# Will this change to a Trainium2 kernel pass its check?

The kernel runs 3 model parts in a row (mamba780, stable3, mt5d) on the 8 cores of one Trainium2 chip. It is written with Tile and Bass and kept as a source tree under src/, which a build step joins into one file. The check builds it, runs it in the instruction-level simulator with the race detector on, and compares the outputs with a reference. The source before the change passes.

## The change

~~~diff
--- /dev/null
+++ b/src/common/clock.py
@@ -0,0 +1,10 @@
+from src.common.arena import BF16
+COLUMNS = 256
+def warm(g, bank, count):
+    k, out = g.consts, g.arena.bank(bank)[:, :COLUMNS]
+    for _ in range(count):
+        g.nc.tensor.matmul(out, k.ident[:], k.ones32[:].bitcast(BF16), start=True, stop=True)
+    if count:
+        g.pe.up(g.nc.tensor.matmul(out, k.ident[:], k.ones32[:].bitcast(BF16), start=True, stop=True))
+        g.finished(k.ident, k.ones32, g.arena.pairs[bank // 2])
+
--- a/src/mamba780/finish.py
+++ b/src/mamba780/finish.py
@@ -2,10 +2,10 @@
 from src.common.arena import F32
 from src.mamba780 import config as c
 Act, Alu, Axis = mybir.ActivationFunctionType, mybir.AluOpType, mybir.AxisListType
-def finish(g, p):
+def finish(g, p, at):
     nc, k, pe, act, dve = g.nc, g.consts, g.pe, g.act, g.dve
     ps = g.arena.bank(0)[:, :c.OUT]
-    sq = dve.up(nc.vector.tensor_reduce(p.sq[:], p.every[:, :, c.OUT:].bitcast(F32).rearrange("p r c -> p (r c)"), Axis.X, Alu.add))
+    sq = at.arrived = dve.up(nc.vector.tensor_reduce(p.sq[:], p.every[:, :, c.OUT:].bitcast(F32).rearrange("p r c -> p (r c)"), Axis.X, Alu.add))
     nc.scalar.wait_ge(dve.sem, sq)
     log = act.up(nc.scalar.activation(p.sq_log[:], p.sq[:], Act.Ln, scale=1.0 / c.INNER, bias=k.eps5[:]))
     nc.scalar.wait_ge(act.sem, log)
--- a/src/mamba780/gate.py
+++ b/src/mamba780/gate.py
@@ -4,7 +4,7 @@
 def gate(g, p, at):
     nc, pe, act, dve = g.nc, g.pe, g.act, g.dve
     shape = [128, c.TILES, 128]
-    ps = g.arena.bank(5)[:, :c.OWN].rearrange("p (m t) -> p m t", m=c.TILES)
+    ps = g.arena.bank(3)[:, :c.OWN].rearrange("p (m t) -> p m t", m=c.TILES)
     nc.tensor.wait_ge(*at.w_z)
     for m in range(c.TILES):
         for kt in range(c.KT):
@@ -18,5 +18,5 @@
     sg = dve.up(nc.vector.scalar_tensor_tensor(p.sg[:], p.gate_tanh[:], 1.0, p.gate[:], Alu.add, Alu.mult))
     nc.vector.wait_ge(dve.sem, max(sg, at.vectors))
     at.sg = dve.up(nc.vector.tensor_tensor(p.sgo[:], p.sg[:], p.g_o.unsqueeze(2).to_broadcast(shape), Alu.mult))
-    g.finished(p.w_z, p.xt, p.gate, p.gate_tanh, p.sg, p.sgo, g.vectors.columns, p.rb, g.arena.pairs[2])
+    g.finished(p.w_z, p.xt, p.gate, p.gate_tanh, p.sg, p.sgo, g.vectors.columns, p.rb, g.arena.pairs[1])
 
--- a/src/mamba780/load.py
+++ b/src/mamba780/load.py
@@ -21,7 +21,7 @@
 def weights(g, p, ins, at, pid):
     u = ins["mamba780_w_u"].rearrange("(p k) c -> p k c", k=c.KT)
     at.w_pair = g.stream.load(p.w_pair, p.w_pair[:], u[:, :, c.INNER:])
+    at.w_z = g.stream.load(p.w_z, p.w_z[:], ins["mamba780_w_z"].rearrange("(p k) c -> p k c", k=c.KT))
     at.w_val = g.stream.load(p.w_val, p.w_val[:], u[:, :, bass.ds(pid * c.OWN, c.OWN)])
-    at.w_z = g.stream.load(p.w_z, p.w_z[:], ins["mamba780_w_z"].rearrange("(p k) c -> p k c", k=c.KT))
     at.w_o = g.stream.load(p.w_o, p.w_o[:], ins["mamba780_w_o"].rearrange("(j p) c -> p j c", p=128))
 
--- a/src/schedule.py
+++ b/src/schedule.py
@@ -2,6 +2,7 @@
 from concourse import mybir
 import concourse.bass as bass
 from src.common import consts
+from src.common.clock import warm
 from src.common.tables import EXP_TANH, LOG_EXP, switch
 from src.mamba780 import conv, decay, finish, gate, links, mix
 from src.mamba780 import load as m_load
@@ -28,48 +29,56 @@
         m_load.weights(g, m, ins, at, at.pid)
         at.rows = g.stream.vectors("rows", nc.sync, g.vectors.loads)
         g.stream.vectors("s_vectors", nc.sync, s_load.vectors(s, ins))
-        s_load.cache(g, s.k, ins["stable3_k_past"])
-        s_load.projections(g, s, ins)
+        s_load.cache(g, s.k[:3], ins["stable3_k_past"])
         switch(g, LOG_EXP)
         at.ready = consts.build(g)
         at.cleared = links.clear(g, m)
         masks.masks(g, s, at)
+        nc.tensor.wait_ge(g.pool.sem, at.ready["ones32"])
+        warm(g, 5, 14)
         conv.diagonals(g, m, at, range(3, 5), at.early, 7)
         m_norm.norm(g, m, at)
         decay.steps(g, m, at)
         switch(g, EXP_TANH)
         conv.diagonals(g, m, at, range(0, 3), at.late, 6)
         at.pair = conv.conv(g, m, at, m.w_pair, at.w_pair, (3, 2), (4, 5))
+        at.vectors = g.vectors.turn(g, at.rows, 7)
+        decay.fade(g, m, at)
+        gate.gate(g, m, at)
+        links.links(g, m, at)
         conv.skips(g, m, at)
-        decay.fade(g, m, at)
-        links.links(g, m, at)
         at.val = conv.conv(g, m, at, m.w_val, at.w_val, (0, 3), (6, 7))
         links.weighted(g, m, at)
-        at.vectors = g.vectors.turn(g, at.rows, 2)
-        gate.gate(g, m, at)
         mix.mix(g, m, at)
         mix.parts(g, m, at)
         switch(g, LOG_EXP)
     x.deal(m.every[:].bitcast(INT32), m.mine[:].bitcast(INT32), "R p S c -> S p R c")
     with g.section("turn a"):
-        turns.turn("ADADADADAD")
+        turns.turn("ADADAD", 0)
     with g.section("mamba out"):
-        finish.finish(g, m)
+        finish.finish(g, m, at)
+        nc.sync.wait_ge(g.dve.sem, at.arrived)
+        s_load.cache(g, s.k[:4], ins["stable3_k_past"], 3)
     x.gather(m.y0[:], m.y[:], "R p c -> S p R c")
     nc.gpsimd.dma_start(out=by_core(outs[0][:, :]), in_=m.y0[:])
     with g.section("turn b"):
-        turns.turn("ADADADADAD")
+        turns.turn("ADADAD", 2)
 def stable(g, m, s, t, at, x, ins, outs, turns):
     nc = g.nc
     with g.section("attention"):
         own = s_load.residual(g, s, m.y0, nc.gpsimd.partition_id())
         s_norm.stats(g, s, at, m.y0)
-        turns.turn("DA")
+        nc.sync.wait_ge(g.dve.sem, at.arrived)
+        turns.tickets = dict(enumerate(s_load.cache(g, s.k, ins["stable3_k_past"], 4), 8))
+        weights = s_load.projections(g, s, ins)
+        turns.turn("DA", 2)
         s_norm.norm(g, s, at, m.y0)
-        turns.turn("ADA")
-        project.project(g, s, at, range(0, 2))
-        turns.turn("DADAD")
-        project.project(g, s, at, range(2, 5))
+        turns.turn("ADADADAD", 2)
+        project.project(g, s, at, range(0, 1), weights)
+        turns.turn("DADA", 0)
+        project.project(g, s, at, range(1, 3), weights)
+        turns.turn("DADA", 0)
+        project.project(g, s, at, range(3, 5), weights)
         v_loads = s_load.cache(g, s.v[:5], ins["stable3_v_past"])
         nc.sync.wait_ge(g.pe.sem, at.h_read)
         s_load.head_weights(g, s, ins, at.pid)
@@ -77,13 +86,25 @@
         nc.sync.wait_ge(g.dve.sem, at.h)
         v_loads += s_load.cache(g, s.v, ins["stable3_v_past"], 5)
         values.clear(g, s, at)
-        project.keep_values(g, s, at)
-        project.turn(g, s, at)
+        project.turn(g, s, at, 0)
         queries.queries(g, s, at)
+        project.turn(g, s, at, 1)
+        project.product(g, s, at)
         softmax.new_scores(g, s, at)
+        scored = []
         for n in range(sc.THIRDS):
+            if n == 2:
+                scores.rows(g, s, at, 0, scored[0])
             scores.scores(g, s, at, turns, n)
-            softmax.softmax(g, s, at, n)
+            scored.append(at.scored)
+        softmax.powers(g, s, at, 0)
+        scores.rows(g, s, at, 1, scored[1])
+        softmax.weights(g, s, at, 0)
+        softmax.powers(g, s, at, 1)
+        scores.rows(g, s, at, 2, scored[2])
+        softmax.weights(g, s, at, 1)
+        softmax.powers(g, s, at, 2)
+        softmax.weights(g, s, at, 2)
         for n in range(sc.THIRDS):
             values.values(g, s, at, v_loads, n)
         values.new_weights(g, s, at)
@@ -117,9 +138,6 @@
         own_attention.scores(g, t, at)
         own_attention.mix(g, t, at)
     x.gather(every1, t.mix[:], "R p t -> S p R t")
-    with g.section("rest out"):
-        out.out(g, s, s.y_rest, s.x_rest, s.wo_rest, 2, sc.REST_OUT)
-    x.gather(t.rests[:], s.y_rest[:], "R p c -> S p R c")
     with g.section("cross attention"):
         halves = add_out.add_out(g, t, at, t.every1, t.wo, t.x, t.x1)
         t_norm.norm(g, t, at, t.x1, 1, halves)
@@ -134,6 +152,9 @@
         cross_attention.softmax(g, t, at)
         cross_attention.mix(g, t, at)
     x.gather(every2, t.cmix[:], "R p t -> S p R t")
+    with g.section("rest out"):
+        out.out(g, s, s.y_rest, s.x_rest, s.wo_rest, 2, sc.REST_OUT)
+    x.gather(t.rests[:], s.y_rest[:], "R p c -> S p R c")
     with g.section("forward"):
         halves = add_out.add_out(g, t, at, t.every2, t.wco, t.x1, t.x2)
         for half in halves:
@@ -154,7 +175,7 @@
     x.gather(t.last[:], t.y[:], "R p c -> S p R c")
     nc.sync.dma_start(out=by_core(outs[2][:, :]), in_=t.last[:])
 def run(g, m, s, t, x, ins, outs):
-    at = SimpleNamespace(pb={}, st={}, diag={})
+    at = SimpleNamespace(pb={}, st={}, diag={}, powers={})
     m.g_o = g.vectors.add(ins["mamba780_g_o"])
     t.gains = [g.vectors.add(ins["mt5d_" + name]) for name in ("g_a", "g_c", "g_m")]
     turns = keys.Keys(g, s)
--- a/src/stable3/keys.py
+++ b/src/stable3/keys.py
@@ -1,9 +1,11 @@
 from src.common.arena import BF16
+from src.common.clock import warm
 from src.stable3 import config as c
 class Keys:
     def __init__(self, g, p):
         self.g, self.p, self.count, self.free, self.turned, self.open = g, p, 0, [None, None], {}, None
-    def turn(self, engines):
+        self.tickets = {}
+    def turn(self, engines, warm_bank=None):
         g = self.g
         nc, pe, act, dve = g.nc, g.pe, g.act, g.dve
         if self.open is not g.open:
@@ -12,6 +14,9 @@
         for letter in engines:
             tile, at = self.p.k[self.count // c.TURNS], self.count % c.TURNS
             flat = tile[:, 1024 * at:1024 * at + 1024]
+            for load in {0: (2 * (self.count // c.TURNS),), 2: (2 * (self.count // c.TURNS) + 1,)}.get(at, ()):
+                if load in self.tickets:
+                    nc.tensor.wait_ge(*self.tickets[load])
             side = self.count % 2
             ps = g.arena.bank(6 + side, BF16)
             if self.free[side]:
@@ -19,6 +24,8 @@
             for i in range(8):
                 last = nc.tensor.transpose(ps[:, 128 * i:128 * i + 128], flat[:, 128 * i:128 * i + 128], g.consts.ident[:])
             done = pe.up(last)
+            if warm_bank is not None:
+                warm(g, warm_bank, 2)
             count, engine, copy = (act, nc.scalar, nc.scalar.copy) if letter == "A" else (dve, nc.vector, nc.vector.tensor_copy)
             engine.wait_ge(pe.sem, done)
             self.free[side] = self.turned[letter] = count.sem, count.up(copy(flat, ps))
--- a/src/stable3/load.py
+++ b/src/stable3/load.py
@@ -9,10 +9,13 @@
             loads.append((p.turn, p.turn[:, i, c.ROT * s:c.ROT * (s + 1)], get(name)[0:1, :].to_broadcast([c.B, c.ROT])))
     return loads
 def projections(g, p, ins):
+    tickets = []
     for i, tile in enumerate(p.w):
+        tickets.append([])
         for j, name in enumerate(("w_q", "w_k", "w_v")):
             rows = ins["stable3_" + name].rearrange("(p k) c -> p k c", k=c.KT)[:, c.GROUP * i:c.GROUP * (i + 1), :]
-            g.stream.load(tile, tile[:, j], rows)
+            tickets[i].append(g.stream.load(tile, tile[:, j], rows))
+    return tickets
 def cache(g, tiles, source, start=0):
     tickets = []
     for first in range(c.IN_TILE * start, c.IN_TILE * len(tiles), c.IN_LOAD):
--- a/src/stable3/norm.py
+++ b/src/stable3/norm.py
@@ -7,7 +7,7 @@
     x = y0[:].rearrange("p r c -> p (r c)")
     at.sin = pool.up(nc.gpsimd.tensor_scalar(p.turn[:, 1, :c.ROT], p.turn[:, 1, :c.ROT], -1.0, None, Alu.mult))
     at.gain = pool.up(nc.gpsimd.tensor_copy(p.gain[:], p.gb[:]))
-    sums = dve.up(nc.vector.tensor_reduce(p.sums[:], x.rearrange("p (i c) -> p i c", i=3), Axis.X, Alu.add))
+    sums = at.arrived = dve.up(nc.vector.tensor_reduce(p.sums[:], x.rearrange("p (i c) -> p i c", i=3), Axis.X, Alu.add))
     nc.vector.wait_ge(dve.sem, sums)
     mean = dve.up(nc.vector.scalar_tensor_tensor(p.sums[:], p.sums[:], 1.0, p.weights[:], Alu.mult, Alu.mult, accum_out=p.mean[:]))
     nc.scalar.wait_ge(dve.sem, mean)
@@ -29,7 +29,7 @@
     nc.tensor.wait_ge(dve.sem, at.h)
     nc.vector.wait_ge(pool.sem, at.gain)
     nc.scalar.wait_ge(pool.sem, at.gain)
-    for bank, tiles in ((0, range(0, 7)), (1, range(7, 13)), (5, range(13, c.KT))):
+    for bank, tiles in ((0, range(0, 6)), (1, range(6, 14)), (5, range(14, c.KT))):
         ps = g.arena.bank(bank, BF16)
         for i, kt in enumerate(tiles):
             turned = nc.tensor.transpose(ps[:, 128 * i:128 * i + 128], p.h[:, kt::c.KT], k.ident[:])
--- a/src/stable3/plan.py
+++ b/src/stable3/plan.py
@@ -17,8 +17,8 @@
             ("gb", [128, 2, c.KT], BF16), ("gain", [128, 2, c.KT], F32), ("turn", [c.B, 2, 2 * c.ROT], BF16),
             ("sums", [128, 3], F32), ("weights", [128, 3], F32), ("mean", [128, 1], F32), ("sq", [128, 2], F32), ("var", [128, 1], F32),
             ("log", [128, 1], F32), ("rstd", [128, 1], F32),
-            ("ht", [128, c.KT, c.B], BF16), ("qk", [c.B, 2, c.HEADS, c.HEAD], F32), ("swap", [c.B, 2, c.HEADS, 2, c.ROT], F32),
-            ("q", [c.B, c.OWN], BF16), ("v_new", [c.B, c.OWN], BF16), ("s_new", [c.B, c.HEADS], F32),
+            ("ht", [128, c.KT, c.B], BF16), ("qk", [c.B, 2, c.OWN], BF16), ("straight", [c.B, 2, c.HEADS, 2 * c.ROT], F32), ("swap", [c.B, 2, c.HEADS, 2, c.ROT], F32),
+            ("v_new", [c.B, c.OWN], BF16), ("s_new", [c.B, c.HEADS], F32),
             ("qt", [c.HEAD, c.B, c.HEADS], BF16), ("shift", [c.HEAD, 320], BF16),
             ("new", [128, c.THIRDS], F32), ("top", [128, c.THIRDS], F32), ("shift_by", [128, c.THIRDS], F32), ("total", [128, c.THIRDS], F32),
             ("p_new", [128, c.THIRDS], F32), ("inverse", [128, c.THIRDS], F32),
--- a/src/stable3/project.py
+++ b/src/stable3/project.py
@@ -1,47 +1,48 @@
 from concourse import mybir
 from src.stable3 import config as c
 Act, Alu, Axis = mybir.ActivationFunctionType, mybir.AluOpType, mybir.AxisListType
-def project(g, p, at, groups):
+def project(g, p, at, groups, tickets):
     nc, pe, act, dve = g.nc, g.pe, g.act, g.dve
     if 0 in groups:
         nc.tensor.wait_ge(dve.sem, at.ht_dve)
         nc.tensor.wait_ge(act.sem, at.ht_act)
     for kt in range(c.GROUP * groups.start, c.GROUP * groups.stop):
+        if kt % c.GROUP == 0:
+            for ticket in tickets[kt // c.GROUP]:
+                nc.tensor.wait_ge(*ticket)
         tile = p.w[kt // c.GROUP]
         for i in range(3):
             last = nc.tensor.matmul(g.arena.bank(2 + i)[:c.B, :c.OWN], p.ht[:, kt, :], tile[:, i, kt % c.GROUP, :],
                                     start=kt == 0, stop=kt == c.KT - 1)
     at.qkv = pe.up(last)
     g.finished(p.ht, *p.w[groups.start:groups.stop], *g.arena.pairs[1:3])
-def keep_values(g, p, at):
-    nc, pe, act = g.nc, g.pe, g.act
+def turn(g, p, at, i):
+    nc, pe, act, dve = g.nc, g.pe, g.act, g.dve
+    ps = g.arena.bank(2 + i)[:c.B, :c.OWN].rearrange("p (h e) -> p h e", h=c.HEADS)
+    out = p.qk[:, i].rearrange("p (h e) -> p h e", h=c.HEADS)
+    nc.vector.wait_ge(pe.sem, at.qkv)
+    nc.vector.wait_ge(g.pool.sem, at.sin)
+    shape = [c.B, c.HEADS, 2 * c.ROT]
+    dve.up(nc.vector.tensor_tensor(p.straight[:, i], ps[:, :, :2 * c.ROT], p.turn[:, 0, :].unsqueeze(1).to_broadcast(shape), Alu.mult))
+    for s in range(2):
+        sin = p.turn[:, 1, c.ROT * s:c.ROT * (s + 1)].unsqueeze(1).to_broadcast([c.B, c.HEADS, c.ROT])
+        crossed = dve.up(nc.vector.tensor_tensor(p.swap[:, i, :, s, :], ps[:, :, c.ROT * (1 - s):c.ROT * (2 - s)], sin, Alu.mult))
+    plain = dve.up(nc.vector.tensor_copy(out[:, :, 2 * c.ROT:], ps[:, :, 2 * c.ROT:]))
+    nc.vector.wait_ge(dve.sem, crossed)
+    at.turned = dve.up(nc.vector.tensor_tensor(out[:, :, :2 * c.ROT], p.straight[:, i], p.swap[:, i].rearrange("p h s r -> p h (s r)"), Alu.add))
+    g.finished(p.qk, p.turn, p.straight, p.swap, g.arena.pairs[1])
+def product(g, p, at):
+    nc, pe, act, dve = g.nc, g.pe, g.act, g.dve
     nc.scalar.wait_ge(pe.sem, at.qkv)
     act.up(nc.scalar.copy(p.v_new[:], g.arena.bank(4)[:c.B, :c.OWN]))
-    g.finished(p.v_new, g.arena.pairs[2])
-def turn(g, p, at):
-    nc, pe, act, dve = g.nc, g.pe, g.act, g.dve
-    both = g.arena.pairs[1][:c.B].rearrange("p (s x) -> p s x", s=2)[:, :, :c.OWN].rearrange("p s (h e) -> p s h e", h=c.HEADS)
-    nc.vector.wait_ge(pe.sem, at.qkv)
-    shape = [c.B, 2, c.HEADS, 2 * c.ROT]
-    straight = dve.up(nc.vector.tensor_tensor(p.qk[:, :, :, :2 * c.ROT], both[:, :, :, :2 * c.ROT], p.turn[:, 0, :].unsqueeze(1).unsqueeze(1).to_broadcast(shape), Alu.mult))
-    nc.vector.wait_ge(g.pool.sem, at.sin)
-    for s in range(2):
-        other = both[:, :, :, c.ROT * (1 - s):c.ROT * (2 - s)]
-        sin = p.turn[:, 1, c.ROT * s:c.ROT * (s + 1)].unsqueeze(1).unsqueeze(1).to_broadcast([c.B, 2, c.HEADS, c.ROT])
-        crossed = dve.up(nc.vector.tensor_tensor(p.swap[:, :, :, s, :], other, sin, Alu.mult))
-    plain = dve.up(nc.vector.tensor_copy(p.qk[:, :, :, 2 * c.ROT:], both[:, :, :, 2 * c.ROT:]))
-    nc.vector.wait_ge(dve.sem, crossed)
-    turned = p.qk[:, :, :, :2 * c.ROT]
-    added = dve.up(nc.vector.tensor_tensor(turned, turned, p.swap[:].rearrange("p i h s r -> p i h (s r)"), Alu.add))
-    nc.vector.wait_ge(dve.sem, added)
-    at.q = dve.up(nc.vector.tensor_copy(p.q[:], p.qk[:, 0].rearrange("p h e -> p (h e)")))
-    product = dve.up(nc.vector.tensor_tensor(p.product[:], p.qk[:, 0], p.qk[:, 1], Alu.mult))
-    nc.vector.wait_ge(dve.sem, product)
+    nc.vector.wait_ge(dve.sem, at.turned)
+    both = dve.up(nc.vector.tensor_tensor(p.product[:].rearrange("p h e -> p (h e)"), p.qk[:, 0], p.qk[:, 1], Alu.mult))
+    nc.vector.wait_ge(dve.sem, both)
     summed = dve.up(nc.vector.tensor_reduce(p.s_new[:], p.product[:], Axis.X, Alu.add))
     nc.vector.wait_ge(dve.sem, summed)
     shape = [c.B, 2, 16, 2]
     new = p.s_new[:].rearrange("p (a l) -> p a l", a=2).unsqueeze(2).to_broadcast(shape)
     for q in range(2):
         at.s_spread = dve.up(nc.vector.tensor_tensor(p.s_spread[:, q], p.by_seq[:, q].unsqueeze(1).unsqueeze(3).to_broadcast(shape), new, Alu.mult))
-    g.finished(p.qk, p.turn, p.swap, p.q, p.product, p.s_new, p.s_spread, p.by_seq, g.arena.pairs[1])
+    g.finished(p.v_new, p.qk, p.product, p.s_new, p.s_spread, p.by_seq, g.arena.pairs[2])
 
--- a/src/stable3/queries.py
+++ b/src/stable3/queries.py
@@ -3,9 +3,9 @@
 def queries(g, p, at):
     nc, k, pe, act, dve = g.nc, g.consts, g.pe, g.act, g.dve
     ps = g.arena.bank(5, BF16)[:c.HEAD, :c.HEADS * c.B]
-    nc.tensor.wait_ge(dve.sem, at.q)
+    nc.tensor.wait_ge(dve.sem, at.turned)
     for h in range(c.HEADS):
-        last = nc.tensor.transpose(ps[:, c.B * h:c.B * h + c.B], p.q[:, c.HEAD * h:c.HEAD * h + c.HEAD], k.ident[:c.B, :c.B])
+        last = nc.tensor.transpose(ps[:, c.B * h:c.B * h + c.B], p.qk[:, 0, c.HEAD * h:c.HEAD * h + c.HEAD], k.ident[:c.B, :c.B])
     done = pe.up(last)
     nc.vector.wait_ge(pe.sem, done)
     qt = dve.up(nc.vector.tensor_copy(p.qt[:], ps.rearrange("p (h b) -> p b h", h=c.HEADS)))
@@ -21,5 +21,5 @@
         engine.wait_ge(pe.sem, done)
         free[side] = count.sem, count.up(copy(p.qb[:, i].rearrange("p m x -> p (m x)"), out))
     at.qb = free
-    g.finished(p.q, p.qt, p.shift, p.qb, k.ident, g.arena.pairs[0], g.arena.pairs[2])
+    g.finished(p.qk, p.qt, p.shift, p.qb, k.ident, g.arena.pairs[0], g.arena.pairs[2])
 
--- a/src/stable3/scores.py
+++ b/src/stable3/scores.py
@@ -17,10 +17,14 @@
                                     start=(i % 8, j) == (0, 0), stop=(i % 8, j) == (7, 4), skip_group_check=True)
             done += count
     at.scored = pe.up(last)
-    nc.vector.wait_ge(pe.sem, at.scored)
+    g.finished(p.qb, *p.k[2 * n:2 * n + 2], banks)
+def rows(g, p, at, n, scored):
+    nc, pe, dve = g.nc, g.pe, g.dve
+    banks = g.arena.pairs[(1, 0, 1)[n]]
+    nc.vector.wait_ge(pe.sem, scored)
     for quarter in range(4):
         quad = slice(32 * quarter, 32 * quarter + 32)
         src = banks[quad, :].rearrange("p (i s x l) -> p x s i l", s=c.LOW, x=4, l=2)[:, quarter]
         at.st[n] = dve.up(nc.vector.transpose(p.st[quad, n, :], src))
-    g.finished(p.qb, p.st, *p.k[2 * n:2 * n + 2], banks)
+    g.finished(p.st, banks)
 
--- a/src/stable3/softmax.py
+++ b/src/stable3/softmax.py
@@ -11,8 +11,8 @@
     nc.scalar.wait_ge(pe.sem, done)
     at.new = act.up(nc.scalar.copy(p.new[:], ps))
     g.finished(p.s_spread, p.third, p.new, p.by_side, p.mask, g.arena.pairs[0])
-def softmax(g, p, at, n):
-    nc, act, dve, pool = g.nc, g.act, g.dve, g.pool
+def powers(g, p, at, n):
+    nc, act, dve = g.nc, g.act, g.dve
     one = slice(n, n + 1)
     nc.vector.wait_ge(dve.sem, max(at.st[n], at.mask))
     nc.vector.wait_ge(act.sem, at.new)
@@ -22,8 +22,12 @@
     shift = dve.up(nc.vector.tensor_scalar(p.shift_by[:, one], p.top[:, one], -c.SCALE, None, Alu.mult))
     nc.scalar.wait_ge(dve.sem, shift)
     act.up(nc.scalar.activation(p.e[:, n, :], p.st[:, n, :], Act.Exp, bias=p.shift_by[:, one], scale=c.SCALE, accum_out=p.total[:, one]))
-    powers = act.up(nc.scalar.activation(p.p_new[:, one], p.new[:, one], Act.Exp, bias=p.shift_by[:, one], scale=c.SCALE))
-    nc.vector.wait_ge(act.sem, powers)
+    at.powers[n] = act.up(nc.scalar.activation(p.p_new[:, one], p.new[:, one], Act.Exp, bias=p.shift_by[:, one], scale=c.SCALE))
+    g.finished(p.top, p.st, p.mask, p.shift_by, p.e, p.total, p.p_new, p.new)
+def weights(g, p, at, n):
+    nc, act, dve, pool = g.nc, g.act, g.dve, g.pool
+    one = slice(n, n + 1)
+    nc.vector.wait_ge(act.sem, at.powers[n])
     total = dve.up(nc.vector.tensor_tensor(p.total[:, one], p.total[:, one], p.p_new[:, one], Alu.add))
     nc.vector.wait_ge(dve.sem, total)
     inverse = dve.up(nc.vector.reciprocal(p.inverse[:, one], p.total[:, one]))
@@ -35,5 +39,5 @@
     for quarter in range(4):
         quad = slice(32 * quarter, 32 * quarter + 32)
         at.pb[n] = dve.up(nc.vector.transpose(p.pb[quad, n, :, :, 2 * quarter:2 * quarter + 2], p.p[quad, n, :].rearrange("p (s x) -> p s x", s=c.LOW)))
-    g.finished(p.top, p.st, p.mask, p.shift_by, p.e, p.total, p.p_new, p.inverse, p.p, p.pb, p.new)
+    g.finished(p.e, p.total, p.p_new, p.inverse, p.p, p.pb)
 
~~~

## Review

The diff reorders calls in src/schedule.py, moves gate from bank 5 to bank 3, and adds warm matmuls. This read of src/schedule.py asks which calls stand around those moves in the old order and how sections are opened.

~~~text
$ cat -n src/schedule.py | sed -n '1,80p'
1	from types import SimpleNamespace
2	from concourse import mybir
3	import concourse.bass as bass
4	from src.common import consts
5	from src.common.tables import EXP_TANH, LOG_EXP, switch
6	from src.mamba780 import conv, decay, finish, gate, links, mix
7	from src.mamba780 import load as m_load
8	from src.mamba780 import norm as m_norm
9	from src.mt5d import add_out, cross_attention, forward, own_attention, prepare, source
10	from src.mt5d import load as t_load
11	from src.mt5d import norm as t_norm
12	from src.stable3 import config as sc
13	from src.stable3 import keys, masks, out, project, queries, scores, softmax, values
14	from src.stable3 import load as s_load
15	from src.stable3 import norm as s_norm
16	Engine = mybir.EngineType
17	ORDERED = {Engine.PE, Engine.Activation, Engine.DVE, Engine.Pool}
18	INT32 = mybir.dt.int32
19	def by_core(columns):
20	    return columns.rearrange("t (r c) -> t r c", r=8)
21	def mamba(g, m, s, at, x, ins, outs, turns):
22	    nc = g.nc
23	    with g.section("mamba in"):
24	        at.x = g.stream.vectors("m_x", nc.scalar, [(m.x, m.x[:], ins["mamba780_x"][:, :])])
25	        at.early = g.stream.vectors("m_early", nc.scalar, m_load.early(m, ins))
26	        at.pid = nc.sync.partition_id()
27	        at.late = g.stream.vectors("m_late", nc.sync, m_load.late(m, ins, at.pid))
28	        m_load.weights(g, m, ins, at, at.pid)
29	        at.rows = g.stream.vectors("rows", nc.sync, g.vectors.loads)
30	        g.stream.vectors("s_vectors", nc.sync, s_load.vectors(s, ins))
31	        s_load.cache(g, s.k, ins["stable3_k_past"])
32	        s_load.projections(g, s, ins)
33	        switch(g, LOG_EXP)
34	        at.ready = consts.build(g)
35	        at.cleared = links.clear(g, m)
36	        masks.masks(g, s, at)
37	        conv.diagonals(g, m, at, range(3, 5), at.early, 7)
38	        m_norm.norm(g, m, at)
39	        decay.steps(g, m, at)
40	        switch(g, EXP_TANH)
41	        conv.diagonals(g, m, at, range(0, 3), at.late, 6)
42	        at.pair = conv.conv(g, m, at, m.w_pair, at.w_pair, (3, 2), (4, 5))
43	        conv.skips(g, m, at)
44	        decay.fade(g, m, at)
45	        links.links(g, m, at)
46	        at.val = conv.conv(g, m, at, m.w_val, at.w_val, (0, 3), (6, 7))
47	        links.weighted(g, m, at)
48	        at.vectors = g.vectors.turn(g, at.rows, 2)
49	        gate.gate(g, m, at)
50	        mix.mix(g, m, at)
51	        mix.parts(g, m, at)
52	        switch(g, LOG_EXP)
53	    x.deal(m.every[:].bitcast(INT32), m.mine[:].bitcast(INT32), "R p S c -> S p R c")
54	    with g.section("turn a"):
55	        turns.turn("ADADADADAD")
56	    with g.section("mamba out"):
57	        finish.finish(g, m)
58	    x.gather(m.y0[:], m.y[:], "R p c -> S p R c")
59	    nc.gpsimd.dma_start(out=by_core(outs[0][:, :]), in_=m.y0[:])
60	    with g.section("turn b"):
61	        turns.turn("ADADADADAD")
62	def stable(g, m, s, t, at, x, ins, outs, turns):
63	    nc = g.nc
64	    with g.section("attention"):
65	        own = s_load.residual(g, s, m.y0, nc.gpsimd.partition_id())
66	        s_norm.stats(g, s, at, m.y0)
67	        turns.turn("DA")
68	        s_norm.norm(g, s, at, m.y0)
69	        turns.turn("ADA")
70	        project.project(g, s, at, range(0, 2))
71	        turns.turn("DADAD")
72	        project.project(g, s, at, range(2, 5))
73	        v_loads = s_load.cache(g, s.v[:5], ins["stable3_v_past"])
74	        nc.sync.wait_ge(g.pe.sem, at.h_read)
75	        s_load.head_weights(g, s, ins, at.pid)
76	        nc.sync.wait_ge(*own)
77	        nc.sync.wait_ge(g.dve.sem, at.h)
78	        v_loads += s_load.cache(g, s.v, ins["stable3_v_past"], 5)
79	        values.clear(g, s, at)
80	        project.keep_values(g, s, at)
~~~

Lines 42 to 49 showed gate last, after skips, links and the value convolution; the change puts it before them, in bank 3, after conv.conv for w_pair with the tuples (3, 2) and (4, 5), with vectors.turn and decay.fade between. This read asks which banks conv, skips and diagonals use and which waits guard them.

~~~text
$ cat -n src/mamba780/conv.py | sed -n '1,75p'
1	from concourse import mybir
2	from src.common.arena import BF16
3	from src.mamba780 import config as c
4	Act, Alu = mybir.ActivationFunctionType, mybir.AluOpType
5	def diagonals(g, p, at, tiles, ticket, bank):
6	    nc, k, pe, act, dve = g.nc, g.consts, g.pe, g.act, g.dve
7	    tp = g.arena.bank(bank, BF16)
8	    nc.tensor.wait_ge(g.pool.sem, at.ready["ident"])
9	    nc.tensor.wait_ge(*ticket)
10	    for m in tiles:
11	        last = nc.tensor.transpose(tp[:, c.TAPS * m:c.TAPS * m + c.TAPS], p.taps[:, 128 * m:128 * m + 128], k.ident[:c.TAPS, :c.TAPS])
12	    done = pe.up(last)
13	    span = slice(c.TAPS * tiles.start, c.TAPS * tiles.stop)
14	    nc.vector.wait_ge(pe.sem, done)
15	    taps = dve.up(nc.vector.tensor_scalar(p.taps_t[:, span], tp[:, span], 0.5, None, Alu.mult))
16	    (nc.vector if tiles.start else nc.scalar).wait_ge(dve.sem, taps)
17	    for m in tiles:
18	        for j in range(c.TAPS):
19	            tap, out = p.taps_t[:, c.TAPS * m + j:c.TAPS * m + j + 1], p.tap_diag[:, m, j, :]
20	            if tiles.start:
21	                at.diag[m] = dve.sem, dve.up(nc.vector.tensor_scalar(out, k.ident[:], tap, None, Alu.mult))
22	            else:
23	                at.diag[m] = act.sem, act.up(nc.scalar.activation(out, k.ident[:], Act.Copy, scale=tap))
24	    g.finished(p.taps, p.taps_t, p.tap_diag, k.ident, g.arena.pairs[bank // 2])
25	def skips(g, p, at):
26	    nc, k, dve = g.nc, g.consts, g.dve
27	    nc.vector.wait_ge(*at.late)
28	    for h in range(c.HEADS):
29	        half = slice(64 * (h % 2), 64 * (h % 2) + 64)
30	        at.skip = dve.up(nc.vector.tensor_scalar(p.skip_diag[half, h // 2, :], k.ident[half, :], p.skip[half, h:h + 1], None, Alu.mult))
31	    g.finished(p.skip, p.skip_diag, k.ident)
32	def conv(g, p, at, weights, ready, tiles, banks):
33	    nc, pe, act, dve = g.nc, g.pe, g.act, g.dve
34	    first, n = tiles
35	    span = slice(first, first + n)
36	    ps = g.arena.bank(banks[0])[:, :128 * n].rearrange("p (m t) -> p m t", m=n)
37	    nc.tensor.wait_ge(*ready)
38	    for m in range(n):
39	        for kt in range(c.KT):
40	            last = nc.tensor.matmul(ps[:, m, :], weights[:, kt, 128 * m:128 * m + 128], p.xt[:, kt, :], start=kt == 0, stop=kt == c.KT - 1)
41	    done = pe.up(last)
42	    nc.vector.wait_ge(pe.sem, done)
43	    nc.vector.wait_ge(dve.sem, at.rb)
44	    wide = dve.up(nc.vector.tensor_tensor(p.wide[:, span, 3:], ps, p.rb[:].unsqueeze(1).to_broadcast([128, n, 128]), Alu.mult))
45	    nc.tensor.wait_ge(dve.sem, wide)
46	    nc.tensor.wait_ge(*at.diag[first + n - 1])
47	    nc.tensor.wait_ge(g.pool.sem, at.cleared)
48	    ps = g.arena.bank(banks[1])[:, :128 * n].rearrange("p (m t) -> p m t", m=n)
49	    for m in range(first, first + n):
50	        for j in range(c.TAPS):
51	            last = nc.tensor.matmul(ps[:, m - first, :], p.tap_diag[:, m, j, :], p.wide[:, m, j:j + 128], start=j == 0, stop=j == c.TAPS - 1)
52	    done = pe.up(last)
53	    nc.scalar.wait_ge(pe.sem, done)
54	    tanh = act.up(nc.scalar.activation(p.tanh[:, span, :], ps, Act.Tanh))
55	    nc.vector.wait_ge(act.sem, tanh)
56	    ready = dve.up(nc.vector.scalar_tensor_tensor(p.ut[:, span, :], p.tanh[:, span, :], 1.0, ps, Alu.add, Alu.mult))
57	    g.finished(p.ut, p.tanh, p.wide, p.tap_diag, p.rb, p.xt, weights, g.arena.pairs[banks[0] // 2], g.arena.pairs[banks[1] // 2])
58	    return ready
~~~

The diff shows gate writing its matmuls into bank 3 and finishing pair 1. This read of src/mamba780/gate.py asks which engines read bank 3 there and which waits stand before its first matmul.

~~~text
$ cat -n src/mamba780/gate.py | sed -n '1,30p'
1	from concourse import mybir
2	from src.mamba780 import config as c
3	Act, Alu = mybir.ActivationFunctionType, mybir.AluOpType
4	def gate(g, p, at):
5	    nc, pe, act, dve = g.nc, g.pe, g.act, g.dve
6	    shape = [128, c.TILES, 128]
7	    ps = g.arena.bank(5)[:, :c.OWN].rearrange("p (m t) -> p m t", m=c.TILES)
8	    nc.tensor.wait_ge(*at.w_z)
9	    for m in range(c.TILES):
10	        for kt in range(c.KT):
11	            last = nc.tensor.matmul(ps[:, m, :], p.w_z[:, kt, 128 * m:128 * m + 128], p.xt[:, kt, :], start=kt == 0, stop=kt == c.KT - 1)
12	    done = pe.up(last)
13	    nc.vector.wait_ge(pe.sem, done)
14	    half = dve.up(nc.vector.scalar_tensor_tensor(p.gate[:], ps, 0.5, p.rb[:].unsqueeze(1).to_broadcast(shape), Alu.mult, Alu.mult))
15	    nc.scalar.wait_ge(dve.sem, half)
16	    tanh = act.up(nc.scalar.activation(p.gate_tanh[:], p.gate[:], Act.Tanh))
17	    nc.vector.wait_ge(act.sem, tanh)
18	    sg = dve.up(nc.vector.scalar_tensor_tensor(p.sg[:], p.gate_tanh[:], 1.0, p.gate[:], Alu.add, Alu.mult))
19	    nc.vector.wait_ge(dve.sem, max(sg, at.vectors))
20	    at.sg = dve.up(nc.vector.tensor_tensor(p.sgo[:], p.sg[:], p.g_o.unsqueeze(2).to_broadcast(shape), Alu.mult))
21	    g.finished(p.w_z, p.xt, p.gate, p.gate_tanh, p.sg, p.sgo, g.vectors.columns, p.rb, g.arena.pairs[2])
~~~

The conv lines use banks 4, 5 for w_pair and 6, 7 for w_val, both with a PE wait on the DVE value wide; gate's DVE line 14 alone reads its bank. This grep follows the moved bank 3 and asks which other src lines name a bank or a pair.

~~~text
$ grep -rnE 'arena\.(bank|pairs)|vectors\.turn' src
src/stable3/norm.py:33:        ps = g.arena.bank(bank, BF16)
src/stable3/norm.py:44:    g.finished(y0, p.mean, p.h, p.rstd, p.gain, p.ht, k.ident, g.arena.pairs[0], g.arena.pairs[2])
src/stable3/queries.py:5:    ps = g.arena.bank(5, BF16)[:c.HEAD, :c.HEADS * c.B]
src/stable3/queries.py:16:        out = g.arena.bank(side)[:, :c.HEADS * c.B]
src/stable3/queries.py:24:    g.finished(p.q, p.qt, p.shift, p.qb, k.ident, g.arena.pairs[0], g.arena.pairs[2])
src/stable3/values.py:17:    ps = g.arena.bank(1)[:c.B, :c.HEADS]
src/stable3/values.py:22:    g.finished(p.p_spread, p.by_pair, p.p_new, p.by_head, p.new_diag, k.ident32, g.arena.pairs[0])
src/stable3/values.py:25:    mix = g.arena.bank(5)[:, :c.HEADS * c.B].rearrange("p (h b) -> p b h", h=c.HEADS)
src/stable3/values.py:38:    g.finished(p.pb, *p.v[2 * n:2 * n + 2], g.arena.pairs[2])
src/stable3/values.py:41:    mix = g.arena.bank(5)[:c.HEAD, :c.HEADS * c.B].rearrange("p (h b) -> p h b", h=c.HEADS)
src/stable3/values.py:48:    g.finished(p.v_new, p.new_diag, p.mix, g.arena.pairs[2])
src/stable3/project.py:12:            last = nc.tensor.matmul(g.arena.bank(2 + i)[:c.B, :c.OWN], p.ht[:, kt, :], tile[:, i, kt % c.GROUP, :],
src/stable3/project.py:15:    g.finished(p.ht, *p.w[groups.start:groups.stop], *g.arena.pairs[1:3])
src/stable3/project.py:19:    act.up(nc.scalar.copy(p.v_new[:], g.arena.bank(4)[:c.B, :c.OWN]))
src/stable3/project.py:20:    g.finished(p.v_new, g.arena.pairs[2])
src/stable3/project.py:23:    both = g.arena.pairs[1][:c.B].rearrange("p (s x) -> p s x", s=2)[:, :, :c.OWN].rearrange("p s (h e) -> p s h e", h=c.HEADS)
src/stable3/project.py:46:    g.finished(p.qk, p.turn, p.swap, p.q, p.product, p.s_new, p.s_spread, p.by_seq, g.arena.pairs[1])
src/stable3/scores.py:4:    banks = g.arena.pairs[(1, 0, 1)[n]]
src/stable3/softmax.py:7:    ps = g.arena.bank(0)[:, :c.THIRDS]
src/stable3/softmax.py:13:    g.finished(p.s_spread, p.third, p.new, p.by_side, p.mask, g.arena.pairs[0])
src/stable3/out.py:6:    ps = g.arena.bank(bank)[:, :cols]
src/stable3/out.py:12:    g.finished(p.every, weights, y, x, g.arena.pairs[bank // 2])
src/stable3/keys.py:16:            ps = g.arena.bank(6 + side, BF16)
src/stable3/keys.py:26:        g.finished(g.consts.ident, g.arena.pairs[3], *self.p.k[start:-(-self.count // c.TURNS)])
src/mamba780/mix.py:7:    ps = g.arena.bank(4)[:, :c.OWN].rearrange("p (m t) -> p m t", m=c.TILES)
src/mamba780/mix.py:21:    g.finished(p.skip_diag, p.ut, p.vd, p.link, p.mg, p.m, p.m2, p.sg, p.sgo, g.arena.pairs[2])
src/mamba780/mix.py:27:        ps = g.arena.bank(bank)[:, :2 * c.OUT]
src/mamba780/mix.py:34:    ps = g.arena.bank(5)[:, :1]
src/mamba780/mix.py:41:    g.finished(p.w_o, p.mg, p.m2, p.mine, k.ones, *g.arena.pairs[:3])
src/mamba780/norm.py:10:        ps = g.arena.bank(half, BF16)
src/mamba780/norm.py:30:    ps = g.arena.bank(2)[:, :128]
src/mamba780/norm.py:34:    g.finished(p.x, p.xt, p.g_a, p.junk, p.ssq, p.log, p.rstd, p.rdiag, p.rb, k.ident, k.ident32, k.ones32, k.eps5, *g.arena.pairs[:2])
src/mamba780/decay.py:6:    ps = g.arena.bank(3)[:, :c.HEADS]
src/mamba780/decay.py:27:    g.finished(p.xt, p.w_dt, p.z, p.z_abs, p.z_exp, p.z_log, p.dt, p.ea, p.adt, p.adt_up, p.rstd, p.dt_bias, p.a_log, k.upto32, g.arena.pairs[1])
src/mamba780/decay.py:32:        ps = g.arena.bank(bank)[:, :128 * n]
src/mamba780/decay.py:36:    g.finished(p.adt_up, p.fade, k.after32, g.arena.pairs[0])
src/mamba780/links.py:13:    ps = g.arena.bank(2)[:, :128]
src/mamba780/links.py:21:    g.finished(p.ut, p.gm, p.fade, p.link, k.upto32, g.arena.pairs[1])
src/mamba780/links.py:24:    ps = g.arena.bank(3, BF16)[:, :c.OWN]
src/mamba780/links.py:35:    g.finished(p.ut, p.vd, p.dt, k.ident, g.arena.pairs[1])
(93 lines in all)
~~~

The gate move also puts it ahead of links and after decay.fade in the diff. This read of src/mamba780/links.py asks which banks links and weighted write, and which waits order them against bank 3 and its reader on DVE.

~~~text
$ cat -n src/mamba780/links.py | sed -n '1,60p'
1	from concourse import mybir
2	from src.common.arena import BF16
3	from src.mamba780 import config as c
4	Alu = mybir.AluOpType
5	def clear(g, p):
6	    nc, pool = g.nc, g.pool
7	    pool.up(nc.gpsimd.memset(p.wide[:, :, 0:3], 0.0))
8	    cleared = pool.up(nc.gpsimd.memset(p.vd[:], 0.0))
9	    g.finished(p.wide, p.vd)
10	    return cleared
11	def links(g, p, at):
12	    nc, k, pe, act, dve = g.nc, g.consts, g.pe, g.act, g.dve
13	    ps = g.arena.bank(2)[:, :128]
14	    nc.tensor.wait_ge(dve.sem, at.pair)
15	    done = pe.up(nc.tensor.matmul(ps, p.ut[:, 3, :], p.ut[:, 4, :], start=True, stop=True))
16	    nc.vector.wait_ge(pe.sem, done)
17	    gm = dve.up(nc.vector.tensor_tensor(p.gm[:], ps, k.upto32[:], Alu.mult))
18	    nc.vector.wait_ge(dve.sem, gm)
19	    nc.vector.wait_ge(act.sem, at.fade)
20	    at.link = dve.up(nc.vector.tensor_tensor(p.link[:], p.fade[:], p.gm[:].unsqueeze(1).to_broadcast([128, c.HEADS, 128]), Alu.mult))
21	    g.finished(p.ut, p.gm, p.fade, p.link, k.upto32, g.arena.pairs[1])
22	def weighted(g, p, at):
23	    nc, k, pe, dve, pool = g.nc, g.consts, g.pe, g.dve, g.pool
24	    ps = g.arena.bank(3, BF16)[:, :c.OWN]
25	    nc.tensor.wait_ge(dve.sem, at.val)
26	    for m in range(c.TILES):
27	        last = nc.tensor.transpose(ps[:, 128 * m:128 * m + 128], p.ut[:, m, :], k.ident[:])
28	    done = pe.up(last)
29	    nc.vector.wait_ge(pe.sem, done)
30	    nc.vector.wait_ge(pool.sem, at.cleared)
31	    for e in range(2):
32	        at.vd = dve.up(nc.vector.tensor_tensor(
33	            p.vd[:, e::2, 64 * e:64 * e + 64], ps.rearrange("p (j e c) -> p j e c", e=2, c=64)[:, :, e, :],
34	            p.dt[:, e::2].unsqueeze(2).to_broadcast([128, c.TILES, 64]), Alu.mult))
35	    g.finished(p.ut, p.vd, p.dt, k.ident, g.arena.pairs[1])
~~~

The diff puts vectors.turn and fade directly behind the pair convolution. This read of src/mamba780/decay.py asks which banks steps and fade use and which engine reads them.

~~~text
$ cat -n src/mamba780/decay.py | sed -n '1,60p'
1	from concourse import mybir
2	from src.mamba780 import config as c
3	Act, Alu = mybir.ActivationFunctionType, mybir.AluOpType
4	def steps(g, p, at):
5	    nc, k, pe, act, dve = g.nc, g.consts, g.pe, g.act, g.dve
6	    ps = g.arena.bank(3)[:, :c.HEADS]
7	    nc.tensor.wait_ge(dve.sem, at.xt)
8	    for kt in range(c.KT):
9	        last = nc.tensor.matmul(ps, p.xt[:, kt, :], p.w_dt[:, kt, :], start=kt == 0, stop=kt == c.KT - 1)
10	    done = pe.up(last)
11	    nc.vector.wait_ge(pe.sem, done)
12	    z = at.z = dve.up(nc.vector.scalar_tensor_tensor(p.z[:], ps, p.rstd[:], p.dt_bias[:], Alu.mult, Alu.add))
13	    nc.scalar.wait_ge(dve.sem, z)
14	    size = act.up(nc.scalar.activation(p.z_abs[:], p.z[:], Act.Abs))
15	    nc.scalar.wait_ge(act.sem, size)
16	    power = act.up(nc.scalar.activation(p.z_exp[:], p.z_abs[:], Act.Exp, scale=-1.0))
17	    nc.scalar.wait_ge(act.sem, power)
18	    act.up(nc.scalar.activation(p.z_log[:], p.z_exp[:], Act.Ln, bias=1.0))
19	    ea = act.up(nc.scalar.activation(p.ea[:], p.a_log[:], Act.Exp))
20	    nc.vector.wait_ge(act.sem, ea)
21	    dt = at.dt = dve.up(nc.vector.scalar_tensor_tensor(p.dt[:], p.z[:], 0.0, p.z_log[:], Alu.max, Alu.add))
22	    nc.vector.wait_ge(dve.sem, dt)
23	    adt = dve.up(nc.vector.scalar_tensor_tensor(p.adt[:], p.dt[:], -1.0, p.ea[:], Alu.mult, Alu.mult))
24	    nc.vector.wait_ge(dve.sem, adt)
25	    shape = [128, c.HEADS, 128]
26	    at.adt_up = dve.up(nc.vector.tensor_tensor(p.adt_up[:], k.upto32[:].unsqueeze(1).to_broadcast(shape), p.adt[:].unsqueeze(2).to_broadcast(shape), Alu.mult))
27	    g.finished(p.xt, p.w_dt, p.z, p.z_abs, p.z_exp, p.z_log, p.dt, p.ea, p.adt, p.adt_up, p.rstd, p.dt_bias, p.a_log, k.upto32, g.arena.pairs[1])
28	def fade(g, p, at):
29	    nc, k, pe, act, dve = g.nc, g.consts, g.pe, g.act, g.dve
30	    nc.tensor.wait_ge(dve.sem, at.adt_up)
31	    for bank, first, n in ((0, 0, 4), (1, 4, 2)):
32	        ps = g.arena.bank(bank)[:, :128 * n]
33	        done = pe.up(nc.tensor.matmul(ps, k.after32[:], p.adt_up[:, first:first + n, :].rearrange("p h t -> p (h t)"), start=True, stop=True))
34	        nc.scalar.wait_ge(pe.sem, done)
35	        at.fade = act.up(nc.scalar.activation(p.fade[:, first:first + n, :].rearrange("p h t -> p (h t)"), ps, Act.Exp))
36	    g.finished(p.adt_up, p.fade, k.after32, g.arena.pairs[0])
~~~

Bank 3: gate's DVE read at gate.py 14 precedes at.val, awaited at links.py 25, and steps' read precedes wide at conv.py 45, so that bank is ordered. Hazards left: warm in bank 0 or 2 over unread banks, key tiles read before their loads, ticket counts, queue order. This read of src/mamba780/mix.py asks which banks mix.parts leaves to be read when turn a warms bank 0.

~~~text
$ cat -n src/mamba780/mix.py | sed -n '1,42p'
1	from concourse import mybir
2	from src.common.arena import F32
3	from src.mamba780 import config as c
4	Act, Alu = mybir.ActivationFunctionType, mybir.AluOpType
5	def mix(g, p, at):
6	    nc, pe, act, dve = g.nc, g.pe, g.act, g.dve
7	    ps = g.arena.bank(4)[:, :c.OWN].rearrange("p (m t) -> p m t", m=c.TILES)
8	    nc.tensor.wait_ge(dve.sem, at.skip)
9	    nc.tensor.wait_ge(dve.sem, at.vd)
10	    for m in range(c.TILES):
11	        nc.tensor.matmul(ps[:, m, :], p.skip_diag[:, m, :], p.ut[:, m, :], start=True, stop=False)
12	        for e in range(2):
13	            last = nc.tensor.matmul(ps[:, m, :], p.vd[:, 2 * m + e, :], p.link[:, 2 * m + e, :], start=False, stop=e == 1)
14	    done = pe.up(last)
15	    nc.vector.wait_ge(pe.sem, done)
16	    nc.vector.wait_ge(dve.sem, at.sg)
17	    at.mg = dve.up(nc.vector.tensor_tensor(p.mg[:], ps, p.sgo[:], Alu.mult))
18	    m = dve.up(nc.vector.tensor_tensor(p.m[:], ps, p.sg[:], Alu.mult))
19	    nc.scalar.wait_ge(dve.sem, m)
20	    at.m2 = act.up(nc.scalar.activation(p.m2[:], p.m[:], Act.Square))
21	    g.finished(p.skip_diag, p.ut, p.vd, p.link, p.mg, p.m, p.m2, p.sg, p.sgo, g.arena.pairs[2])
22	def parts(g, p, at):
23	    nc, k, pe, act, dve = g.nc, g.consts, g.pe, g.act, g.dve
24	    nc.tensor.wait_ge(*at.w_o)
25	    nc.tensor.wait_ge(dve.sem, at.mg)
26	    for i, bank in enumerate((0, 1, 2, 3)):
27	        ps = g.arena.bank(bank)[:, :2 * c.OUT]
28	        for m in range(c.TILES):
29	            last = nc.tensor.matmul(ps, p.mg[:, m, :], p.w_o[:, m, 2 * c.OUT * i:2 * c.OUT * (i + 1)], start=m == 0, stop=m == c.TILES - 1)
30	        done = pe.up(last)
31	        out, count, copy = p.mine[:, 2 * i:2 * i + 2, :c.OUT], *((act, nc.scalar.copy) if i % 2 else (dve, nc.vector.tensor_copy))
32	        (nc.scalar if i % 2 else nc.vector).wait_ge(pe.sem, done)
33	        count.up(copy(out, ps.rearrange("p (s c) -> p s c", s=2)))
34	    ps = g.arena.bank(5)[:, :1]
35	    nc.tensor.wait_ge(act.sem, at.m2)
36	    for m in range(c.TILES):
37	        last = nc.tensor.matmul(ps, p.m2[:, m, :], k.ones[:], start=m == 0, stop=m == c.TILES - 1)
38	    done = pe.up(last)
39	    nc.vector.wait_ge(pe.sem, done)
40	    dve.up(nc.vector.tensor_copy(p.mine[:, :, c.OUT:].bitcast(F32), ps.unsqueeze(1).to_broadcast([128, 8, 1])))
41	    g.finished(p.w_o, p.mg, p.m2, p.mine, k.ones, *g.arena.pairs[:3])
~~~

parts writes banks 0 to 3 on PE and a DVE copy reads bank 0 (mix.py 33), while in these lines PE waits only for m2 afterwards (35), so a warm in bank 0 depends on what the section opening does. This read of src/stable3/keys.py asks what turns do on PE before the first warm, and which tile each count takes.

~~~text
$ cat -n src/stable3/keys.py | sed -n '1,34p'
1	from src.common.arena import BF16
2	from src.stable3 import config as c
3	class Keys:
4	    def __init__(self, g, p):
5	        self.g, self.p, self.count, self.free, self.turned, self.open = g, p, 0, [None, None], {}, None
6	    def turn(self, engines):
7	        g = self.g
8	        nc, pe, act, dve = g.nc, g.pe, g.act, g.dve
9	        if self.open is not g.open:
10	            self.open, self.free, self.turned = g.open, [None, None], {}
11	        start = self.count // c.TURNS
12	        for letter in engines:
13	            tile, at = self.p.k[self.count // c.TURNS], self.count % c.TURNS
14	            flat = tile[:, 1024 * at:1024 * at + 1024]
15	            side = self.count % 2
16	            ps = g.arena.bank(6 + side, BF16)
17	            if self.free[side]:
18	                nc.tensor.wait_ge(*self.free[side])
19	            for i in range(8):
20	                last = nc.tensor.transpose(ps[:, 128 * i:128 * i + 128], flat[:, 128 * i:128 * i + 128], g.consts.ident[:])
21	            done = pe.up(last)
22	            count, engine, copy = (act, nc.scalar, nc.scalar.copy) if letter == "A" else (dve, nc.vector, nc.vector.tensor_copy)
23	            engine.wait_ge(pe.sem, done)
24	            self.free[side] = self.turned[letter] = count.sem, count.up(copy(flat, ps))
25	            self.count += 1
26	        g.finished(g.consts.ident, g.arena.pairs[3], *self.p.k[start:-(-self.count // c.TURNS)])
~~~

The same diff relies on g.section, g.finished, stream.load tickets and arena pairs. This grep of src/common asks where these and the waits they make are defined, so that warm in bank 0 and the key tickets can be judged.

~~~text
$ grep -rnE 'def |tile_critical|wait_ge|sem_clear|semaphore|ones32|pairs|SLOTS|% |ident' src/common
src/common/section.py:2:    def __init__(self, tc, name):
src/common/section.py:3:        self.sem, self.n = tc.alloc_semaphore(name), 0
src/common/section.py:4:    def up(self, instruction):
src/common/section.py:9:    def __init__(self, tc, arena, consts, vectors, stream):
src/common/section.py:13:    def section(self, name):
src/common/section.py:15:    def finished(self, *tensors):
src/common/section.py:20:    def __init__(self, program, name):
src/common/section.py:22:        self.guard = program.tc.tile_critical(name=name, done=self.done)
src/common/section.py:23:    def __enter__(self):
src/common/section.py:31:    def __exit__(self, *error):
src/common/arena.py:6:    def __init__(self, arena, start, end):
src/common/arena.py:8:    def again(self, skip=0):
src/common/arena.py:10:    def take(self, name, shape, dtype, owner=None):
src/common/arena.py:22:    def __init__(self, nc, stack):
src/common/arena.py:28:        self.pairs = [nc.alloc_psum_tensor(f"pair{i}", [128, 1024], F32) for i in range(4)]
src/common/arena.py:29:    def bank(self, i, dtype=F32):
src/common/arena.py:30:        span = self.pairs[i // 2][:, 512 * (i % 2):512 * (i % 2) + 512]
src/common/stream.py:3:    def __init__(self, tc):
src/common/stream.py:5:        self.ring = [tc.alloc_semaphore(f"load{i}") for i in range(DEPTH)]
src/common/stream.py:7:    def enter(self, done):
src/common/stream.py:9:    def load(self, tensor, out, source):
src/common/stream.py:10:        slot = self.issued % DEPTH
src/common/stream.py:13:            self.nc.sync.wait_ge(sem, self.counts[slot])
src/common/stream.py:19:    def vectors(self, name, engine, loads, *sources):
src/common/stream.py:20:        sem, count = self.tc.alloc_semaphore(name), 16 * len(loads)
src/common/tables.py:2:def switch(g, name):
src/common/consts.py:5:    def __init__(self, region):
src/common/consts.py:7:        def take(name, shape, dtype):
src/common/consts.py:9:        self.ident = take("ident", [128, 128], BF16)
src/common/consts.py:10:        self.ident32 = take("ident32", [128, 128], F32)
src/common/consts.py:11:        self.ones32 = take("ones32", [128, 128], F32)
src/common/consts.py:17:def build(program):
src/common/consts.py:21:    for name, sign, compare in (("ident", 1, Alu.is_equal), ("ident32", 1, Alu.is_equal), ("ones32", 0, None),
src/common/consts.py:26:            nc.gpsimd.wait_ge(pool.sem, filled)
src/common/vectors.py:4:    def __init__(self, region):
src/common/vectors.py:8:    def add(self, source):
src/common/vectors.py:14:    def turn(self, g, ticket, bank):
src/common/vectors.py:17:        nc.tensor.wait_ge(*ticket)
src/common/vectors.py:18:        done = pe.up(nc.tensor.transpose(ps[:, :self.used], self.rows[:self.used, :], g.consts.ident[:self.used, :self.used]))
src/common/vectors.py:19:        nc.vector.wait_ge(pe.sem, done)
(45 lines in all)
~~~

keys.py 16 to 24 show no PE wait on bank 0 readers, so turn a depends on section ordering; src/common/section.py opens each section with tile_critical (line 22). The scores hunk moves the DVE wait and the transposes into rows, which is called later. This read of src/stable3/scores.py asks what PE waits for before scores write pair 1 for n 2 and pair 0 for n 1.

~~~text
$ cat -n src/stable3/scores.py | sed -n '1,30p'
1	from src.stable3 import config as c
2	def scores(g, p, at, keys, n):
3	    nc, pe, dve = g.nc, g.pe, g.dve
4	    banks = g.arena.pairs[(1, 0, 1)[n]]
5	    for ready in [*at.qb, *keys.turned.values()]:
6	        nc.tensor.wait_ge(*ready)
7	    if n == 1:
8	        nc.tensor.wait_ge(g.act.sem, at.new)
9	    elif n == 2:
10	        nc.tensor.wait_ge(dve.sem, at.st[0])
11	    for i in range(c.IN_THIRD):
12	        pair = c.IN_THIRD * n + i
13	        tile, done = p.k[pair // c.IN_TILE], 0
14	        for j, (first, shifts) in enumerate(c.CUTS):
15	            count, chunk, col = len(shifts), 128 * (5 * (pair % c.IN_TILE) + j), 64 * i + 8 * first
16	            last = nc.tensor.matmul(banks[:, col:col + 8 * count], tile[:, chunk:chunk + 128], p.qb[:, done:done + count, pair, :],
17	                                    start=(i % 8, j) == (0, 0), stop=(i % 8, j) == (7, 4), skip_group_check=True)
18	            done += count
19	    at.scored = pe.up(last)
20	    nc.vector.wait_ge(pe.sem, at.scored)
21	    for quarter in range(4):
22	        quad = slice(32 * quarter, 32 * quarter + 32)
23	        src = banks[quad, :].rearrange("p (i s x l) -> p x s i l", s=c.LOW, x=4, l=2)[:, quarter]
24	        at.st[n] = dve.up(nc.vector.transpose(p.st[quad, n, :], src))
25	    g.finished(p.qb, p.st, *p.k[2 * n:2 * n + 2], banks)
~~~

scores.py 5 to 10 answer: PE waits at.qb and turned values, at.new for n 1, at.st[0] for n 2, so rows(0) before n 2 orders pair 1. Open: memory shared by the earlier gate outputs, the later rest out and the key tiles, and section entry. This grep asks how regions are reused over all of src.

~~~text
$ grep -rnE 'again\(|take\(|owner|\("(gate|gate_tanh|adt_up|rests|y_rest|x_rest|wo_rest|w_z|w_dt|qk)"|plan\.|Region\(' src
src/stable3/plan.py:5:        def take(region, name, shape, dtype):
src/stable3/plan.py:6:            tensor = region.take("s_" + name, shape, dtype)
src/stable3/plan.py:8:        keys, values, first, second, third = (x.again() for x in (r.keys, r.values, r.first, r.second, r.third))
src/stable3/plan.py:9:        self.k = [keys.take(f"s_k{i}", [128, c.IN_TILE * c.ROW], BF16) for i in range(c.PAIRS // c.IN_TILE)]
src/stable3/plan.py:10:        self.v = [values.take(f"s_v{i}", [128, c.IN_TILE * c.ROW], BF16) for i in range(c.PAIRS // c.IN_TILE)]
src/stable3/plan.py:11:        self.w = [third.take(f"s_w{i}", [128, 3, c.GROUP, c.OWN], BF16) for i in range(c.KT // c.GROUP)]
src/stable3/plan.py:12:        take(first, "wo_head", [c.HEAD, 32, c.HEAD_OUT], BF16)
src/stable3/plan.py:13:        take(first, "wo_rest", [c.HEAD, 32, c.REST_OUT], BF16)
src/stable3/plan.py:14:        take(r.first.again(), "h", [128, c.D], BF16)
src/stable3/plan.py:15:        take(second, "every", [c.HEAD, 32 * c.B + 32], BF16)
src/stable3/plan.py:20:            ("ht", [128, c.KT, c.B], BF16), ("qk", [c.B, 2, c.HEADS, c.HEAD], F32), ("swap", [c.B, 2, c.HEADS, 2, c.ROT], F32),
src/stable3/plan.py:30:            ("x_head", [c.B, c.HEAD_OUT], BF16), ("x_rest", [c.B, c.REST_OUT], BF16),
src/stable3/plan.py:32:            take(r.rest, name, shape, dtype)
src/stable3/plan.py:33:        work = r.third.again()
src/stable3/plan.py:39:            ("y_head", [c.B, c.HEAD_OUT], BF16), ("y_rest", [c.B, c.REST_OUT], BF16),
src/stable3/plan.py:41:            take(work, name, shape, dtype)
src/mamba780/plan.py:6:        work = r.values.again()
src/mamba780/plan.py:7:        def take(region, name, shape, dtype):
src/mamba780/plan.py:8:            tensor = region.take("m_" + name, shape, dtype, self.tensors)
src/mamba780/plan.py:10:        first, second = r.first.again(), r.second.again()
src/mamba780/plan.py:11:        take(first, "w_pair", [128, c.KT, 256], BF16)
src/mamba780/plan.py:12:        take(first, "w_val", [128, c.KT, c.OWN], BF16)
src/mamba780/plan.py:13:        take(first, "w_z", [128, c.KT, c.OWN], BF16)
src/mamba780/plan.py:14:        take(second, "w_o", [128, c.TILES, c.D], BF16)
src/mamba780/plan.py:16:            ("x", [128, c.D], BF16), ("x_own", [128, c.OUT], BF16), ("w_dt", [128, c.KT, c.HEADS], BF16),
src/mamba780/plan.py:23:            ("adt_up", [128, c.HEADS, 128], F32), ("fade", [128, c.HEADS, 128], BF16),
src/mamba780/plan.py:27:            ("gate", [128, c.TILES, 128], F32), ("gate_tanh", [128, c.TILES, 128], F32), ("sg", [128, c.TILES, 128], F32),
src/mamba780/plan.py:32:            take(work, name, shape, dtype)
src/mamba780/plan.py:33:        inbox = r.values.again(55040)
src/mamba780/plan.py:34:        take(inbox, "every", [128, 8, c.PART], BF16)
src/mamba780/plan.py:35:        take(inbox, "y0", [128, 8, c.OUT], BF16)
src/common/arena.py:8:    def again(self, skip=0):
src/common/arena.py:9:        return Region(self.arena, self.start + skip, self.end)
src/common/arena.py:10:    def take(self, name, shape, dtype, owner=None):
src/common/arena.py:18:        if owner is not None:
src/common/arena.py:19:            owner.append(tensor)
src/common/arena.py:27:            setattr(self, name, Region(self, start, end))
src/common/consts.py:7:        def take(name, shape, dtype):
src/common/consts.py:8:            return region.take(name, shape, dtype, self.tensors)
src/common/consts.py:9:        self.ident = take("ident", [128, 128], BF16)
(57 lines in all)
~~~

Regions answer: mamba lays its work tiles in one run, so gate shares no bytes within it; k lies in keys, w lies in third. Among the rest out tiles, wo_rest, every and y_rest lie in first, second and third, and now live past cross attention. This read of src/mt5d/plan.py, the likely counterpart, asks whether its tiles reuse those regions.

~~~text
$ cat -n src/mt5d/plan.py | sed -n '1,70p'
1	from src.common.arena import BF16, F32
2	from src.mt5d import config as c
3	class Plan:
4	    def __init__(self, r, spare):
5	        def take(region, name, shape, dtype):
6	            setattr(self, name, region.take("t_" + name, shape, dtype))
7	        keys, values = r.keys.again(), r.values.again()
8	        for name, shape in (
9	            ("wq", [128, c.KT, c.QK]), ("wk", [128, c.KT, c.QK]), ("wv", [128, c.KT, c.OWN]), ("wo", [c.OWN, 8, c.D]),
10	            ("mem", [128, c.MT, c.D]), ("wck", [128, c.KT, c.QK]), ("wcv", [128, c.KT, c.OWN]), ("wcq", [128, c.KT, c.QK]),
11	            ("wco", [c.OWN, 8, c.D]), ("wg", [128, c.KT, c.HID]), ("wu", [128, c.KT, c.HID]), ("wd", [128, c.HT, c.D]),
12	            ("x", [c.T, 8, c.OWN]), ("every1", [c.OWN, 8 * c.T]), ("every2", [c.OWN, 8 * c.T]),
13	            ("every3", [c.T, 8, c.OWN]), ("last", [c.T, 8, c.OWN]), ("rests", [c.T, 8, 224]),
14	        ):
15	            take(keys, name, shape, BF16)
16	        for name, shape in (
17	            ("qt", [128, 2, c.T]),
18	            ("v", [c.T, 2, c.OWN]),
19	            ("cv", [128, c.MT, 2, c.OWN]),
20	            ("hide", [c.T, 2, c.T]),
21	        ):
22	            take(spare, name, shape, BF16)
23	        for name, shape, dtype in (
24	            ("junk", [c.T, c.D], BF16), ("ssq", [c.T, 1], F32), ("log", [c.T, 1], F32), ("rstd", [c.T, 1], F32), ("rdiag", [c.T, c.T], F32),
25	            ("rb", [128, c.T], F32), ("xt", [128, c.KT, c.T], BF16), ("kt", [128, c.T], BF16),
26	            ("top", [c.T, 2], F32), ("tops", [c.T, 4], F32), ("bias", [c.T, 2], F32), ("total", [c.T, 2], F32), ("totals", [c.T, 4], F32), ("inverse", [c.T, 2], F32),
27	            ("e", [c.T, 2, c.T], BF16), ("p", [c.T, 2, c.T], BF16), ("pt", [c.T, 2 * c.T], BF16), ("mix", [c.OWN, c.T], BF16),
28	            ("mt", [128, c.KT, c.MEM], BF16), ("ckt", [128, c.MEM], BF16), ("ce", [c.T, 2, c.MEM], BF16), ("cp", [c.T, 2, c.MEM], BF16),
29	            ("cpt", [128, 2, c.MT * c.T], BF16), ("cmix", [c.OWN, c.T], BF16),
30	            ("x1", [c.T, c.D], BF16), ("x2", [c.T, c.D], BF16), ("x2_own", [c.T, c.OWN], BF16),
31	            ("gate", [128, c.HT, c.T], F32), ("act", [128, c.HT, c.T], F32), ("up", [128, c.HT, c.T], F32), ("hid", [128, c.HT, c.T], BF16),
32	            ("parts", [c.T, 8, c.OWN], BF16), ("y", [c.T, c.OWN], BF16),
33	        ):
34	            take(values, name, shape, dtype)
~~~

src/mt5d/plan.py 7 to 34 answers: these tiles take keys, values and spare, while wo_rest, every and y_rest lie in first, second and third; where spare lies was not read. Open: section entry waits in src/common/section.py, stream.py's ring, and the config constants. Does the changed kernel pass the check?

## Verdict

1. The change moves gate to bank 3 and earlier, adds warm matmuls, delays key and weight loads, splits scores and softmax, and moves rest out. 2. Bank 3: steps' DVE read (decay.py 12) precedes wide, awaited by PE at conv.py 45 before gate; gate's read (gate.py 14) precedes at.val, awaited at links.py 25. xt and rb are used by conv before. Closed. 3. Bank 7: vectors.turn follows the same wait at conv.py 45, later than the taps read (15); w_val's second product waits for its own wide. Closed. 4. Scores: scores.py 5-10 wait for at.qb, turned keys, at.new for n 1 and, for n 2, at.st[0]; rows(0) is now issued before n 2. Pair 1 in n 0 against turn(1)'s read rests on new_scores likely waiting for s_spread, unread. 5. Loads: PE waits for the new tickets in keys.turn and project; at.arrived is raised by the first DVE reduction, so sync likely cannot block. Ring depth and the key constants unread. 6. Memory: mamba's gate tiles lie in one run (mamba780/plan.py 6-32), mt5d's in keys, values and spare, rest out's wo_rest, every and y_rest in first, second, third. qk shrinks to bf16 and q goes, while straight comes. 7. The weightiest risk: warm in bank 0 in turn a after parts' DVE read (mix.py 33). keys.py has no PE wait for the readers of bank 0; a new section likely waits for finished pairs (mix.py 41), unread, so open. It is weighed as ordered, and the kernel likely passes.

Forecast: passes.

## The check

~~~text
tile_stack_mamba780_stable3_mt5d.py: 43 modules, 1525 lines
Relative error of output 0 in the simulator: 3.768e-03
Relative error of output 1 in the simulator: 4.822e-03
Relative error of output 2 in the simulator: 7.800e-03
1 passed
~~~

## What the pass rests on

The kernel passed, with relative errors between 3.768e-03 and 7.800e-03. The change moved the loads of p.w into the attention section and gave project their tickets, so the PE waits there are the new guard named in the diff. This patch removes these waits alone; does the check find the matmuls unordered against the loads?

In src/stable3/project.py the three lines that begin with the test kt % c.GROUP == 0 make PE wait for the loads of each weight tile p.w. Since the change, s_load.projections issues those loads inside the attention section, the same section in which project reads the tiles, so no section entry can cover them. The other PE waits in project are for ht_dve and ht_act, which DVE and Activation raise. Without the ticket waits the matmuls should read p.w while its DMA is not ordered before them.

~~~diff
--- a/src/stable3/project.py
+++ b/src/stable3/project.py
@@ -7,9 +7,6 @@
         nc.tensor.wait_ge(dve.sem, at.ht_dve)
         nc.tensor.wait_ge(act.sem, at.ht_act)
     for kt in range(c.GROUP * groups.start, c.GROUP * groups.stop):
-        if kt % c.GROUP == 0:
-            for ticket in tickets[kt // c.GROUP]:
-                nc.tensor.wait_ge(*ticket)
         tile = p.w[kt // c.GROUP]
         for i in range(3):
             last = nc.tensor.matmul(g.arena.bank(2 + i)[:c.B, :c.OWN], p.ht[:, kt, :], tile[:, i, kt % c.GROUP, :],
~~~

The check should fail: likely either the race detector reports a data race between a load of p.w on the DMA side and a PE matmul, or the read of s_w is reported as uninitialized because the bytes have not arrived.

~~~text
tile_stack_mamba780_stable3_mt5d.py: 43 modules, 1522 lines
E   concourse.bass_interp.WorkerRaceCondition: Worker process crashed during simulation: 1 (exit code 1), 2 (exit code 1), 3 (exit code 1), 4 (exit code 1), 5 (exit code 1), 6 (exit code 1), 7 (exit code 1), 8 (exit code 1)
E   Worker 1 raised bass_rust.RaceCondition: Single-core race (core 0)
E   READ(timed_kernel/s_w0_167) without proper synchronization with prior op WRITE(timed_kernel/s_w0_167) that updates load0 to 48, but this READ only waited on load0 >= 32. The prior op is SDMA packets on HWDGE queue of SP (qSPDynamicHW) engines 0,1,2,3,4,5,6,7,8,9,10,11,12,13,14,15 (#29 on engine 0).
E   Prior Instruction I-990 :  SP DMACopy wait:S[load0]>=32 out=[dt.bfloat16@timed_kernel/s_w0_167_set:[[3840, 128], [1, 1280]]] in=[dt.bfloat16@stable3_w_q_set:[[6400, 128], [1, 1280]]] queue=qSPDynamicHW mode=Copy oob_is_err=True cce_op=AluOpType.bypass single_packet=False ant_dge_precooked=True  update:S[load0]+=16 layer=timed_kernel
E   Current Instruction I-1206 :  PE Matmult wait:S[act]>=48 out=[dt.float32@pair1_set:[[1024, 96], [1, 320]]] in=[dt.bfloat16@timed_kernel/s_w0_167_set:[[3840, 128], [1, 320]], dt.bfloat16@timed_kernel/s_ht_186_set:[[1920, 128], [1, 96]]] start_tensor_calc=True stop_tensor_calc=False tile_size=(128, 128) tile_position=(0, 0)  layer=timed_kernel
E   Prior WRITE AP: PhysicalAccessPattern(ap=[[3840, 128], [1, 1280]], offset=0, dtype=dt.bfloat16, dynamic_ap_info=None, memref='timed_kernel/s_w0_167', memsetref='timed_kernel/s_w0_167_set', shape_register=None, bass_ap=None)
E   Current READ AP: PhysicalAccessPattern(ap=[[3840, 128], [1, 320]], offset=0, dtype=dt.bfloat16, dynamic_ap_info=None, memref='timed_kernel/s_w0_167', memsetref='timed_kernel/s_w0_167_set', shape_register=None, bass_ap=None)
E   Shadow view of prior WRITE:765
E   Shadow view of current READ:826
E   Prior Instruction Traceback:
E     File "test_sim_stack_mamba780_stable3_mt5d.py", line 1161, in test_tile_stack_mamba780_stable3_mt5d
E       _rtest()
E     File "test_sim_stack_mamba780_stable3_mt5d.py", line 867, in test_tile_stack_mamba780_stable3_mt5d
E       _ret = tile_stack_mamba780_stable3_mt5d_kernel(tc, ins, outs)
E     File "src/main.py:33, in tile_stack_mamba780_stable3_mt5d_kernel
E       schedule__run(g, m, s, t, common_exchange__Exchange(cc), ins, outs)
E     File "src/schedule.py:183, in schedule__run
E       schedule__stable(g, m, s, t, at, x, ins, outs, turns)
E     File "src/schedule.py:73, in schedule__stable
E       weights = stable3_load__projections(g, s, ins)
E     File "src/stable3/load.py:17, in stable3_load__projections
E       tickets[i].append(g.stream.load(tile, tile[:, j], rows))
E     File "src/common/stream.py:14, in load
E       self.nc.sync.dma_start(out=out, in_=source).then_inc(sem, 16)
E   Current Instruction Traceback:
E     File "test_sim_stack_mamba780_stable3_mt5d.py", line 1161, in test_tile_stack_mamba780_stable3_mt5d
E       _rtest()
E     File "test_sim_stack_mamba780_stable3_mt5d.py", line 867, in test_tile_stack_mamba780_stable3_mt5d
E       _ret = tile_stack_mamba780_stable3_mt5d_kernel(tc, ins, outs)
E     File "src/main.py:33, in tile_stack_mamba780_stable3_mt5d_kernel
E       schedule__run(g, m, s, t, common_exchange__Exchange(cc), ins, outs)
E     File "src/schedule.py:183, in schedule__run
E       schedule__stable(g, m, s, t, at, x, ins, outs, turns)
E     File "src/schedule.py:77, in schedule__stable
E       stable3_project__project(g, s, at, range(0, 1), weights)
E     File "src/stable3/project.py:12, in stable3_project__project
E       last = nc.tensor.matmul(g.arena.bank(2 + i)[:stable3_config__B, :stable3_config__OWN], p.ht[:, kt, :], tile[:, i, kt % stable3_config__GROUP, :],
E   caused by RuntimeError: in instruction I-1206: OpDebugInfo(OpDebugInfoData { op_name: None, tensorizer_id: None, filename: Some("tile_stack_mamba780_stable3_mt5d.py"), lineno: Some(996), bass_funcname: Some("stable3_project__project"), kernel_name: Some("test_tile_stack_mamba780_stable3_mt5d:timed_kernel"), 
E   (The other workers' errors are in this exception's `raised`, and on stderr.)
1 failed
~~~

## Why

The changed kernel passed. In src/schedule.py, s_load.projections now stands inside the attention section, and src/stable3/project.py makes PE wait for the load tickets of each p.w tile before its matmuls read it. With only those waits removed, the race detector reported a RaceCondition: a PE matmul read s_w0 having waited only for load0 >= 32, while the DMACopy on qSPDynamicHW raises load0 to 48. This bears out the ticket waits alone; the runs do not isolate gate in bank 3, the warm matmuls, the key tickets or the reordered score rows.

To carry away: the kernel passed without ticket waits in project while the p.w loads stood in "mamba in"; with loads and matmuls both in "attention", it passed with those waits and failed without them.

Read before the verdict: src/schedule.py:1-80, src/mamba780/conv.py:1-75, src/mamba780/gate.py:1-30, src/mamba780/links.py:1-60, src/mamba780/decay.py:1-60, src/mamba780/mix.py:1-42, src/stable3/keys.py:1-34, src/stable3/scores.py:1-30, src/mt5d/plan.py:1-70.
